# Will this change to a Trainium2 kernel pass its check?

The kernel runs 3 model parts in a row (cnx2, whispe, mpt1b) on the 8 cores of one Trainium2 chip. It is written with Tile and Bass and kept as a source tree under src/, which a build step joins into one file. The check builds it, runs it in the instruction-level simulator with the race detector on, and compares the outputs with a reference. The source before the change passes.

## The change

~~~diff
--- a/src/cnx2/conv.py
+++ b/src/cnx2/conv.py
@@ -14,7 +14,7 @@
             marks = {}
             for j in range(TAPS):
                 out, tap = t["diag"][:, k * TAPS + j, :], t["cols1"][:, COL_TAPS + j * 8 + k:COL_TAPS + j * 8 + k + 1]
-                if j < 4:
+                if j < 4 - k % 2:
                     marks[0] = dve.mark(nc.vector.tensor_scalar_mul(out, ident[:], tap))
                 elif j < 6:
                     marks[1] = act.mark(nc.scalar.activation(out, ident[:], ACT.Copy, scale=tap))
@@ -28,7 +28,7 @@
             ps = bank[:]
             for k in range(4):
                 at = (4 * half + k) * 128
-                m = nc.tensor.matmul(ps[:, k * WINDOW:(k + 1) * WINDOW], t["xw"][:, at:at + 128], t["move"][:, :], start=True, stop=True)
+                m = nc.tensor.matmul(ps[:, k * WINDOW:(k + 1) * WINDOW], t["xw"][:, at:at + 128], t["move"][:124, :], start=True, stop=True)
             m = pe.mark(m)
             lane, copy = ((act, nc.scalar.copy), (dve, nc.vector.tensor_copy))[half]
             lane.wait(m)
--- a/src/cnx2/plan.py
+++ b/src/cnx2/plan.py
@@ -9,7 +9,7 @@
     "xT0": ("s1", 0, [128, 4, 102], BF), "xT1": ("s1", 832, [128, 4, 102], BF), "z1": ("s1", 1664, [96, 1024], BF),
     "hs1a": ("s1", 3712, [128, 4, 96], BF), "hs1b": ("s1", 4480, [128, 4, 96], BF),
     "xr1": ("s1", 5248, [96, 1024], BF), "ls1": ("s1", 7296, [128, 1024], BF),
-    "rows1": ("s1", 9344, [72, 128], BF), "move": ("s1", 9600, [124, 102], BF), "move32": ("s1", 11040, [124, 102], F32),
+    "rows1": ("s1", 9344, [72, 128], BF), "move": ("s1", 9600, [128, 102], BF), "move32": ("s1", 11040, [128, 102], F32),
     "junk1": ("s1", 9856, [128, 384], BF),
     "st1": ("s1", 10624, [96, 2, 6], F32), "mv1": ("s1", 10688, [96, 2], F32), "rs1": ("s1", 10720, [96, 1], F32),
     "nm1": ("s1", 10752, [96, 1], F32), "sq1": ("s1", 10784, [128, 8], F32), "size1": ("s1", 10816, [128, 4], F32),
--- a/src/common/consts.py
+++ b/src/common/consts.py
@@ -16,8 +16,8 @@
     "brows": ("const", 4576, [128, 1024], BF), "power": ("const", 6624, [128, 2], F32),
 }
 def window_table():
-    r, i, j = np.arange(8)[:, None, None], np.arange(124)[None, :, None], np.arange(102)[None, None, :]
-    return (92 * r + i == 96 * r - 3 + j).astype(np.float32)
+    r, i, j = np.arange(8)[:, None, None], np.arange(128)[None, :, None], np.arange(102)[None, None, :]
+    return ((92 * r + i == 96 * r - 3 + j) & (i < 124)).astype(np.float32)
 def identities(nc, t):
     make_identity(nc, t["ident"][:])
     nc.vector.memset(t["ones"][:], 1.0)
--- a/src/common/warm.py
+++ b/src/common/warm.py
@@ -1,7 +1,7 @@
-def warm(g, n, bank, data):
+def warm(g, n, bank, data, by="ident"):
     t, L, nc = g.t, g.lanes, g.nc
     with L.section(f"warm{L.pe.n}") as done:
         for i in range(n):
-            m = nc.tensor.matmul(bank[:], t["ident"][:], data[:, 0, :512], start=True, stop=True)
-        done(L.pe.mark(m), t["ident"], data, bank)
+            m = nc.tensor.matmul(bank[:], t[by][:], data[:, :512] if len(data.shape) == 2 else data[:, 0, :512], start=True, stop=True)
+        done(L.pe.mark(m), t[by], data, bank)
 
--- a/src/schedule.py
+++ b/src/schedule.py
@@ -28,7 +28,9 @@
     nc, t, st = g.nc, g.t, g.stream
     st.issue("load.window", load1.window(g))
     st.issue("load.vectors1", load1.vectors(g), queue=nc.scalar)
+    act_table(g, ACT.Gelu_apprx_tanh)
     consts.identities(nc, t)
+    warm(g, 8, g.banks[5], t["brows"], by="ones")
     st.issue("load.up1", load1.up_weights(g))
     g.K, g.V = load3.cache(g, "K"), load3.cache(g, "V")
     g.wo2, g.mlp2, g.w3 = load2.out_weights(g), load2.mlp(g), load3.weights(g)
@@ -41,7 +43,7 @@
         flip(g, c, (b[3 + c % 2 * 2], b[4 + c % 2 * 2]))
     columns(g, "2", t["rows2"], config2.N_COLS, b[7], t["cols2"])
     warm(g, 4, b[7], t["wup1a"])
-    st.issue("load.down1", load1.down_weights(g) + g.K[3:5] + load1.residual(g) + load2.qkv_weights(g) + g.wo2[:1], after=[t["h1b"]])
+    st.issue("load.down1", load1.down_weights(g) + g.K[3:5] + load1.residual(g) + load2.qkv_weights(g), after=[t["h1b"]])
     consts.selections(g.nc, t)
     fold(g)
     up(g)
@@ -55,7 +57,7 @@
         down(g, c)
         send(g, c)
     down(g, 3)
-    st.issue("load.V1", g.V[1:2], after=[t["yr12"]])
+    st.issue("load.V1", g.V[1:2] + g.wo2[:1], after=[t["yr12"]])
     merge(g, False)
 def enter_whispe(g):
     t, b, st = g.t, g.banks, g.stream
@@ -71,12 +73,12 @@
     warm(g, 6, b[7], t["wdn1"])
     st.issue("load.o2", g.wo2[1:] + g.mlp2[:1] + load3.vectors(g), after=[t["h2b"]])
     qkv(g)
-    g.root.collect("y0", t["y0"], 4)
 def first_rows(g):
     t, b, st = g.t, g.banks, g.stream
     scores, biggest, soft, weigh, value, keep = (
         (lambda q, f=f: f(g, q)) for f in (attend.scores, attend.biggest, attend.soft, attend.weigh, attend.value, attend.keep))
     scores(0), biggest(0), soft(0), scores(1), scores(2), weigh(0), biggest(1), value(0), keep(0)
+    g.root.collect("y0", t["y0"], 4)
     st.issue("load.w3", g.mlp2[1:] + g.w3, after=[t["rmixA"]])
     soft(1), biggest(2), scores(3)
     for q in range(1, 7):
@@ -91,19 +93,18 @@
             keep(q - 2)
         if q == 4:
             oproj(g, True, b[0])
+    pair_norm(g, "_A", b[0][:], t["zA"], b[0], config2.EPS, keep=t["x2A"])
     act_table(g, ACT.Gelu_apprx_tanh)
-    pair_norm(g, "_A", b[0][:], t["zA"], b[0], config2.EPS, keep=t["x2A"])
     weigh(7), value(6), keep(5)
     to_channels(g, "whispe.chanA", t["zA"], (b[0], b[3]), (t["hAa"], t["hAb"]), (t["cols2"], config2.COL_GM), config2.COL_BM)
     value(7), keep(6), keep(7)
     mlp_first.up_down(g, b[0], b[2:4])
-    merge(g, True)
     columns(g, "3", t["rows3"], 16, b[3], t["cols3"])
     qkv3.slope_bias(g)
     clear_weights(g)
+    oproj(g, False, b[4])
     mlp_first.owned(g, b[0])
     st.issue("load.V", g.V[2:] + load3.out_weights(g), after=[t["rsA"]])
-    oproj(g, False, b[4])
     pair_norm(g, "_B", b[4][:], t["zB"], b[4], config2.EPS, keep=t["x2B"])
     to_channels(g, "whispe.chanB", t["zB"], b[5:7], (t["hsBa"], t["hsBb"]), (t["cols2"], config2.COL_GM), config2.COL_BM)
     for c in "ab":
@@ -112,29 +113,30 @@
 def next_token(g):
     t, b = g.t, g.banks
     pair_norm(g, "_3", t["y1A"][:], t["z3"], t["y1A"], config3.EPS)
-    act_table(g, ACT.Exp)
     qkv3.channels(g, b[1:3])
     qkv3.qkv(g, b[0], b[3])
-    scores(g, b[1], b[2])
-    mix(g, b[0], b[3], b[6])
-    g.root.collect("y0B", t["y0B"], 4)
-    act_table(g, ACT.Gelu_apprx_tanh)
     mlp.up(g, 0, b[4])
     mlp.up(g, 1, b[5])
-    out3.residual(g, b[1:3])
+    act_table(g, ACT.Exp)
+    scores(g, b[1], b[2])
+    act_table(g, ACT.Gelu_apprx_tanh)
+    mlp.up(g, 2, b[4])
+    mix(g, b[0], b[3], b[6])
+    mlp.up(g, 3, b[5])
+    mlp.down(g, 0, (b[2], b[4]))
+    mlp.down(g, 1, (b[5], b[7]))
+    out3.residual(g, (b[1], b[3]))
     out3.project(g, b[0])
-    mlp.up(g, 2, b[4])
-    mlp.up(g, 3, b[5])
+    mlp.down(g, 2, (b[2], b[4]))
+    mlp.down(g, 3, (b[5], b[7]))
+    out3.finish(g)
+    merge(g, True)
+    g.root.collect("y0B", t["y0B"], 4)
     g.root.store("y0", g.outs[0])
-    g.root.store("y0B", g.outs[0])
-    out3.finish(g)
-    mlp.down(g, 0, b[3:5])
-    mlp.down(g, 1, b[5:7])
-    mlp.down(g, 2, b[3:5])
-    mlp.down(g, 3, b[5:7])
     for c in range(2):
         mlp.total(g, c, b[c])
         g.root.store(f"y1{c}", g.outs[1])
+    g.root.store("y0B", g.outs[0])
 def act_table(g, func):
     with g.lanes.section(f"table.{func.name}"):
         g.lanes.act.mark(g.nc.scalar.preload_act_table(func))
--- a/src/whispe/attend.py
+++ b/src/whispe/attend.py
@@ -54,7 +54,7 @@
         dst = t["mixT"][:, 4 * (q % 2):4 * (q % 2) + 4, q // 2, :]
         done(L.dve.mark(nc.vector.tensor_scalar(dst, out[:, :64].rearrange("p (r i) -> p r i", i=16), bias, None, ALU.add)), t["mixT"], out, t["cols2"])
     if q == 0:
-        g.ex.gather(t["rmixA"][:], t["mixA"][:], "R p q -> S p R q")
+        g.ex.gather(t["rmixA"][:], t["mixA"][:], "R p q -> S p R q", alone=True)
     if q == 7:
         g.ex.scatter(t["rmix"][:], t["mixT"][:].rearrange("p s t i -> p (s t i)"), "R p (S c) -> S p R c")
 
~~~

## Review

No result has been printed before this one. The change touches conv.py, the tile plan, the window table, warm, the order of sections in schedule.py, and the exchange in attend.py. Which order of sections does schedule.py hold before the change, from its first line to line 80?

~~~text
$ cat -n src/schedule.py | sed -n '1,80p'
1	from src.cnx2 import load as load1
2	from src.cnx2.conv import conv
3	from src.cnx2.down import down, send
4	from src.cnx2.fold import fold
5	from src.cnx2.grn import scale, sizes
6	from src.cnx2.merge import merge
7	from src.cnx2.norm import norm
8	from src.cnx2.up import up
9	from src.common import consts
10	from src.common.consts import ACT
11	from src.common.norm import pair_norm
12	from src.common.transpose import columns, to_channels
13	from src.common.warm import warm
14	from src.mpt1b import config as config3, load as load3, out as out3, qkv as qkv3
15	from src.mpt1b.cache import flip
16	from src.mpt1b.mix import clear_weights, mix
17	from src.mpt1b.scores import scores
18	from src.whispe import attend, config as config2, load as load2, mlp, mlp_first
19	from src.whispe.oproj import oproj
20	from src.whispe.qkv import qkv
21	def run(g):
22	    begin(g)
23	    layer_1(g)
24	    enter_whispe(g)
25	    first_rows(g)
26	    next_token(g)
27	def begin(g):
28	    nc, t, st = g.nc, g.t, g.stream
29	    st.issue("load.window", load1.window(g))
30	    st.issue("load.vectors1", load1.vectors(g), queue=nc.scalar)
31	    consts.identities(nc, t)
32	    st.issue("load.up1", load1.up_weights(g))
33	    g.K, g.V = load3.cache(g, "K"), load3.cache(g, "V")
34	    g.wo2, g.mlp2, g.w3 = load2.out_weights(g), load2.mlp(g), load3.weights(g)
35	    st.issue("load.K0", g.K[:3] + load2.vectors(g) + load2.bias_rows(g))
36	def layer_1(g):
37	    t, b, st = g.t, g.banks, g.stream
38	    conv(g)
39	    norm(g)
40	    for c in range(3):
41	        flip(g, c, (b[3 + c % 2 * 2], b[4 + c % 2 * 2]))
42	    columns(g, "2", t["rows2"], config2.N_COLS, b[7], t["cols2"])
43	    warm(g, 4, b[7], t["wup1a"])
44	    st.issue("load.down1", load1.down_weights(g) + g.K[3:5] + load1.residual(g) + load2.qkv_weights(g) + g.wo2[:1], after=[t["h1b"]])
45	    consts.selections(g.nc, t)
46	    fold(g)
47	    up(g)
48	    sizes(g)
49	    flip(g, 3, (b[3], b[4]))
50	    flip(g, 4, (b[5], b[6]))
51	    st.issue("load.K5", g.K[5:] + g.V[:1], after=[t["allp1"]])
52	    scale(g)
53	    act_table(g, ACT.Exp)
54	    for c in range(3):
55	        down(g, c)
56	        send(g, c)
57	    down(g, 3)
58	    st.issue("load.V1", g.V[1:2], after=[t["yr12"]])
59	    merge(g, False)
60	def enter_whispe(g):
61	    t, b, st = g.t, g.banks, g.stream
62	    pair_norm(g, "_2", b[6][:], t["z2"], b[6], config2.EPS, keep=t["y0"])
63	    to_channels(g, "whispe.enter", t["z2"], b[3:5], (t["hs2a"], t["hs2b"]), (t["cols2"], config2.COL_GA), config2.COL_BA)
64	    for c in "ab":
65	        g.ex.gather(t["h2" + c][:], t["hs2" + c][:], "R p k c -> S p k R c", alone=(c == "b"))
66	    for h in range(2):
67	        g.ex.gather(t["yA"][:, h, :], t["y0"][64 * h:64 * h + 16, :], "R i c -> S (R i) c")
68	    send(g, 3)
69	    for c in range(5, 8):
70	        flip(g, c, (b[3 + c % 2 * 2], b[4 + c % 2 * 2]))
71	    warm(g, 6, b[7], t["wdn1"])
72	    st.issue("load.o2", g.wo2[1:] + g.mlp2[:1] + load3.vectors(g), after=[t["h2b"]])
73	    qkv(g)
74	    g.root.collect("y0", t["y0"], 4)
75	def first_rows(g):
76	    t, b, st = g.t, g.banks, g.stream
77	    scores, biggest, soft, weigh, value, keep = (
78	        (lambda q, f=f: f(g, q)) for f in (attend.scores, attend.biggest, attend.soft, attend.weigh, attend.value, attend.keep))
79	    scores(0), biggest(0), soft(0), scores(1), scores(2), weigh(0), biggest(1), value(0), keep(0)
80	    st.issue("load.w3", g.mlp2[1:] + g.w3, after=[t["rmixA"]])
~~~

The lines gave the order from begin to first_rows line 80. Plan changes raise move and move32 to 128 rows, which touches space shared by s1 tiles. Which tiles and offsets does src/cnx2/plan.py hold?

~~~text
$ cat -n src/cnx2/plan.py | sed -n '1,60p'
1	from src.cnx2.config import CHUNKS
2	from src.common.consts import BF, F32
3	PLAN = {
4	    "wup1a": ("wa", 0, [128, 4, 512], BF), "wup1b": ("wa", 4096, [128, 4, 512], BF), "wdn1": ("wa", 8192, [128, 4, 1024], BF),
5	    "xw": ("hd", 0, [124, 1024], BF), "hid1a": ("hd", 2048, [128, 4, 384], BF), "hid1b": ("hd", 5120, [128, 4, 384], BF),
6	    "diag": ("d", 0, [128, 56, 128], BF),
7	    **{f"{n}1{c}": (region, 2048 * tiles[0], [128, len(tiles), 1024], BF) for n, region in (("yp", "d"), ("yr", "yr")) for c, tiles in enumerate(CHUNKS)},
8	    "h1a": ("h1", 0, [128, 8, 4, 96], BF), "h1b": ("h1", 6144, [128, 8, 4, 96], BF),
9	    "xT0": ("s1", 0, [128, 4, 102], BF), "xT1": ("s1", 832, [128, 4, 102], BF), "z1": ("s1", 1664, [96, 1024], BF),
10	    "hs1a": ("s1", 3712, [128, 4, 96], BF), "hs1b": ("s1", 4480, [128, 4, 96], BF),
11	    "xr1": ("s1", 5248, [96, 1024], BF), "ls1": ("s1", 7296, [128, 1024], BF),
12	    "rows1": ("s1", 9344, [72, 128], BF), "move": ("s1", 9600, [124, 102], BF), "move32": ("s1", 11040, [124, 102], F32),
13	    "junk1": ("s1", 9856, [128, 384], BF),
14	    "st1": ("s1", 10624, [96, 2, 6], F32), "mv1": ("s1", 10688, [96, 2], F32), "rs1": ("s1", 10720, [96, 1], F32),
15	    "nm1": ("s1", 10752, [96, 1], F32), "sq1": ("s1", 10784, [128, 8], F32), "size1": ("s1", 10816, [128, 4], F32),
16	    "part1": ("s1", 10848, [128, 1], F32), "allp1": ("s1", 10880, [128, 8], F32), "tot1": ("s1", 10912, [128, 4], F32),
17	    "inv1": ("s1", 10944, [128, 1], F32), "sc1": ("s1", 10976, [128, 4], F32), "gs1": ("s1", 11008, [128, 4], F32),
18	    "y0": ("s2", 0, [128, 512], BF), "y0B": ("s2", 1024, [64, 512], BF),
19	}
20	ARRIVALS = ("h1a", "h1b", "allp1", "yr10", "yr11", "yr12", "yr13")
~~~

The plan puts move at s1 9600 with 102 columns of BF and move32 at s1 11040; the change alters partition counts alone, with xw left at 124 rows. How does src/main.py build g, its tiles, banks, moves and lanes?

~~~text
$ cat -n src/main.py | sed -n '1,70p'
1	from contextlib import ExitStack
2	from types import SimpleNamespace
3	from src.cnx2 import plan as plan1
4	from src.common import consts
5	from src.common.arena import Arena
6	from src.common.exchange import GROUPS, Exchange
7	from src.common.order import Lanes
8	from src.common.root import Root
9	from src.common.stream import Stream
10	from src.mpt1b import plan as plan3
11	from src.schedule import run
12	from src.whispe import plan as plan2
13	ALL = ("core_a", "core_b", "hbm")
14	def input_shard_spec():
15	    cols, rows, vec = (None, ALL), (ALL, None), (ALL,)
16	    return {
17	        "cnx2_w_up0": cols, "cnx2_b_up0": vec, "cnx2_grn0": vec, "cnx2_w_down0": rows,
18	        "whispe_w_q": cols, "whispe_b_q": vec, "whispe_w_k": cols, "whispe_b_k": vec, "whispe_w_v": cols, "whispe_b_v": vec,
19	        "whispe_w_up": cols, "whispe_b_up": vec, "whispe_w_down": rows,
20	        "mpt1b_w_q": cols, "mpt1b_w_k": cols, "mpt1b_w_v": cols, "mpt1b_slope": vec,
21	        "mpt1b_k_past": (None, ALL, None, None), "mpt1b_v_past": (None, ALL, None, None),
22	    }
23	def tile_stack_cnx2_whispe_mpt1b_kernel(tc, ins, outs):
24	    nc = tc.nc
25	    with ExitStack() as stack:
26	        arena = Arena(nc, stack)
27	        t = {}
28	        for plan in (consts.PLAN, plan1.PLAN, plan2.PLAN, plan3.PLAN):
29	            t.update(arena.place_all(plan))
30	        g = SimpleNamespace(
31	            nc=nc, tc=tc, ins=ins, outs=outs, t=t, banks=arena.banks, lanes=Lanes(tc), stream=Stream(tc),
32	            pid=nc.sync.partition_id(), moves=nc.inline_tensor(consts.window_table(), name="moves"),
33	        )
34	        g.root = Root(g)
35	        stack.enter_context(tc.manual_schedule())
36	        arrivals = [t[n][:] for n in plan1.ARRIVALS + plan2.ARRIVALS + plan3.ARRIVALS] + g.root.arrivals()
37	        g.ex = Exchange(stack.enter_context(tc.collective(replica_groups=GROUPS, shared_outs=arrivals, sems=32)))
38	        run(g)
~~~

main.py line 35 enters manual_schedule and line 37 opens a collective with 32 semaphores over arrivals. The next concern is memory shared by tiles whose last readers move. The reordered token steps use mpt1b tiles. Which regions and offsets does src/mpt1b/plan.py give?

~~~text
$ cat -n src/mpt1b/plan.py | sed -n '1,18p'
1	from src.common.consts import BF, F32
2	from src.mpt1b.config import CHUNKS, PER
3	PLAN = {
4	    **{f"K{c}": ("ks", 4096 * c, [128, PER, 2, 128], BF) for c in range(CHUNKS)},
5	    **{f"V{c}": ("ks", 4096 * c, [128, PER, 2, 128], BF) for c in range(CHUNKS)},
6	    **{f"KT{c}": ("kt", 4096 * c, [128, PER, 2, 2, 64], BF) for c in range(CHUNKS)},
7	    "wq3": ("wa", 0, [128, 16, 256], BF), "wk3": ("wa", 8192, [128, 16, 256], BF), "wv3": ("d", 0, [128, 16, 256], BF),
8	    "wo3": ("yr", 0, [128, 16, 2, 128], BF),
9	    "rmix3": ("h1", 8192, [128, 8, 128], BF), "ry2": ("hd", 0, [128, 8, 128], BF),
10	    "z3": ("s1", 0, [128, 512], BF),
11	    "h3la": ("s1", 1024, [128, 4, 64], BF), "h3lb": ("s1", 1536, [128, 4, 64], BF), "h3ha": ("s1", 2048, [128, 4, 64], BF), "h3hb": ("s1", 2560, [128, 4, 64], BF),
12	    "qT3": ("s1", 3072, [128, 128], BF), "prod3": ("s1", 3328, [128, 128], F32), "vT3": ("s1", 3840, [128, 128], F32),
13	    "S3": ("s1", 4352, [128, 128], F32), "T3": ("s1", 4864, [128, 129], F32), "P3": ("s1", 5408, [128, 128], BF),
14	    "D3": ("s1", 5920, [128, 128], BF), "mix3": ("s1", 6176, [128, 128], BF), "pT3": ("s1", 11584, [128, 2, 64, 2], BF),
15	    "o3": ("s1", 6432, [128, 128], BF), "y1r": ("s1", 6944, [128, 1024], BF), "y2": ("s1", 8992, [128, 1024], BF),
16	    "rows3": ("s1", 11264, [16, 128], BF), "mx3": ("s1", 11520, [128, 1], F32), "sm3": ("s1", 11552, [128, 1], F32),
17	}
18	ARRIVALS = ("rmix3", "ry2")
~~~

The mpt1b plan puts wo3 at yr 0, where plan1 puts yr1 tiles, and y1r, y2, o3 and mix3 over the s1 span of xr1 and ls1. merge(g, True) moves behind these. Which tiles does src/cnx2/merge.py read and write?

~~~text
$ cat -n src/cnx2/merge.py | sed -n '1,20p'
1	from src.cnx2.config import CHUNKS
2	def merge(g, rest):
3	    t, L, nc, b = g.t, g.lanes, g.nc, g.banks
4	    pe, act, dve, pool = L.all
5	    rows, at, chunks, bank = (32, 64, (3,), b[7]) if rest else (64, 0, (0, 1, 2), b[6])
6	    with L.section("cnx2.merge" + "B" * rest) as done:
7	        half = [(bank[rows * h:rows * h + rows, :], slice(512 * h, 512 * h + 512)) for h in range(2)]
8	        for out, cols in half:
9	            nc.tensor.matmul(out, t["ident"][:96, at:at + rows], t["xr1"][:, cols], start=True, stop=False)
10	        for out, cols in half:
11	            nc.tensor.matmul(out, t["pick"][:, 0, :rows], t["brows"][:, cols], start=False, stop=False)
12	        for c in chunks:
13	            for n, tile in enumerate(CHUNKS[c]):
14	                for out, cols in half:
15	                    mm = nc.tensor.matmul(out, t["sel"][:, tile, :rows], t[f"yr1{c}"][:, n, cols], start=False, stop=(tile in (3, 5)))
16	        m = pe.mark(mm)
17	        done(m, bank, t["ident"], t["xr1"], t["pick"], t["brows"], t["sel"], *(t[f"yr1{c}"] for c in chunks))
18	        if rest:
19	            act.wait(m)
20	            done(act.mark(nc.scalar.copy(t["y0B"][:], bank[:64, :])), bank, t["y0B"])
~~~

merge.py lines 9 and 15 read xr1 and yr13 on PE. xr1 spans s1 5248 to 7296, since 1024 BF columns take 2048 bytes, and plan3 puts P3 at 5408, D3 at 5920, mix3 at 6176, o3 at 6432 and y1r at 6944. How does src/common/arena.py place tiles that share bytes?

~~~text
$ cat -n src/common/arena.py | sed -n '1,34p'
1	from concourse import mybir
2	SIZE = 212480
3	REGIONS, _at = {}, 0
4	for _name, _bytes in (
5	    ("const", 8192),
6	    ("wa", 16384),
7	    ("wb", 38912),
8	    ("ks", 32768),
9	    ("kt", 32768),
10	    ("d", 14336),
11	    ("h1", 12288),
12	    ("hd", 8192),
13	    ("yr", 12288),
14	    ("s1", 12544),
15	    ("s2", 23808),
16	):
17	    REGIONS[_name] = (_at, _bytes)
18	    _at += _bytes
19	assert _at <= SIZE, _at
20	class Arena:
21	    def __init__(self, nc, stack):
22	        self.nc = nc
23	        stack.enter_context(nc.sbuf_tensor("arena", [128, SIZE], mybir.dt.uint8))
24	        self.base = nc.sbuf_base - SIZE
25	        self.banks = [stack.enter_context(nc.psum_tensor(f"bank{i}", [128, 512], mybir.dt.float32)) for i in range(8)]
26	    def place(self, name, region, at, shape, dtype):
27	        size = mybir.dt.size(dtype)
28	        for n in shape[1:]:
29	            size *= n
30	        start, room = REGIONS[region]
31	        assert at % 32 == 0 and at + size <= room, (name, at, size, room)
32	        return self.nc.alloc_sbuf_tensor_at(name, shape, dtype, offset=self.base + start + at)
33	    def place_all(self, plan):
34	        return {n: self.place(n, *where) for n, where in plan.items()}
~~~

arena.py line 32 places each tile at a fixed offset in one arena, so tiles that share bytes are views on the same memory and nothing in arena.py preserves xr1. The next question is whether the steps now ahead of merge(g, True) write these bytes. Which tiles does src/mpt1b/mix.py write?

~~~text
$ cat -n src/mpt1b/mix.py | sed -n '1,34p'
1	from src.common.consts import ALU, BF
2	from src.mpt1b.config import PER
3	def clear_weights(g):
4	    with g.lanes.section("mpt1b.clear") as done:
5	        done(g.lanes.pool.mark(g.nc.gpsimd.memset(g.t["pT3"][:], 0.0)), g.t["pT3"])
6	def mix(g, b_p, b_d, b_m):
7	    t, L, nc = g.t, g.lanes, g.nc
8	    pe, act, dve, pool = L.all
9	    caches, pT = [t[f"V{c}"] for c in range(8)], t["pT3"]
10	    with L.section("mpt1b.mix") as done:
11	        ps = b_p[:].bitcast(BF)
12	        for q in range(2):
13	            for h in range(2):
14	                hp = slice(64 * h, 64 * h + 64)
15	                m = nc.tensor.transpose(ps[hp, 64 * q:64 * q + 64], t["P3"][hp, 64 * q:64 * q + 64], t["ident"][hp, hp])
16	        m = pe.mark(m)
17	        done(m, t["P3"])
18	        for h, (lane, copy) in enumerate(((dve, nc.vector.tensor_copy), (act, nc.scalar.copy))):
19	            hp = slice(64 * h, 64 * h + 64)
20	            lane.wait(m)
21	            done(lane.mark(copy(pT[hp, :, :, h], ps[hp, :128].rearrange("p (q b) -> p q b", q=2))), pT, b_p)
22	        m_p = (dve, dve.n), (act, act.n)
23	        dve.wait(pe.mark(nc.tensor.matmul(b_d[:, :128], t["ones"][:], t["D3"][:], start=True, stop=True)))
24	        m_new = dve.mark(nc.vector.tensor_tensor(t["vT3"][:], t["vT3"][:], b_d[:, :128], ALU.mult))
25	        pe.wait(*m_p)
26	        for b in range(64):
27	            for q in range(2):
28	                m = nc.tensor.matmul(b_m[:, 2 * b:2 * b + 2], caches[b // PER][:, b % PER, q, :], pT[:, q, b, :], start=(q == 0), stop=(q == 1))
29	        m = pe.mark(m)
30	        done(m, *caches, pT, t["ones"], t["D3"], t["ident"], b_p, b_d, b_m)
31	        dve.wait(m, m_new)
32	        by_head = lambda a: a.rearrange("p (h b) -> p h b", h=2)
33	        done(dve.mark(nc.vector.tensor_tensor(by_head(t["mix3"][:]), by_head(t["vT3"][:]), b_m[:, :128].rearrange("p (b h) -> p h b", h=2), ALU.add)), t["mix3"], t["vT3"], b_d, b_m)
34	    g.ex.gather(t["rmix3"][:], t["mix3"][:], "R p c -> S p R c")
~~~

mix.py line 33 writes mix3 at s1 6176 to 6432, which lies inside xr1, before the moved merge reads xr1 on PE. Whether this ends as a bad read, wrong values or a refusal depends on the libraries. Which pages under docs say what the simulator does with reads of SBUF that overlapping tensors have overwritten?

~~~text
$ grep -rnE '(uninitiali[sz]ed|unwritten|overlapping|overlap(s)? (in|on|with) (bytes|memory|SBUF)|another tensor|alloc_sbuf_tensor_at|stale|clobber)' docs
(library or docs, not printed)
~~~

02-tile.md line 154 said that, outside a critical body and at its edges, Tile orders accesses to tensors that alloc_sbuf_tensor_at placed on shared bytes under different names as it orders overlapping accesses to a single tensor. The write of mix3 and the read of xr1 lie in different sections, so a race between them is unlikely. What does a read through the older name yield: which lines of lib speak of aliases or of reads of released tensors?

~~~text
$ grep -rnE '(reads? (of )?(freed|released|dead|uninit|garbage|poison)|[Pp]oison|use.after.(free|release)|no longer (holds|owns|live)|now (holds|belongs|owned)|shadow_mem|ShadowMem|shadow memory|written_by|last_writer|wrong tensor)' lib/concourse
(library or docs, not printed)
~~~

The lines showed ShadowMemory at bass_interp.py line 72, but not what a read through an older alias meets. Which lines of the stub for the interpreter describe ShadowMemory and its checks on reads?

~~~text
$ grep -rnE '(class \w*Shadow|check_read|mark_written|tensor_id|alloc_id|memset_id|memloc|memory_location|Memory(Access|Read)|read_mem|unaccessed)' lib/concourse/bass_interp_rust.pyi
(library or docs, not printed)
~~~

The grep pointed to class ShadowMemory at line 446 of bass_interp_rust.pyi. The class of failure depends on whether that shadow tracks which tensor wrote the bytes. What do lines 440 to 500 state of its reads and writes?

~~~text
$ cat -n lib/concourse/bass_interp_rust.pyi | sed -n '440,500p'
(library or docs, not printed)
~~~

Lines 461 to 463 of the stub state that, with check_uninitialized_reads at its default of True, a read raises when its bytes were last written through another tensor, so a read of xr1 over mix3 would raise. Is xr1 filled again before the moved merge, and which yr1 tiles form chunk 3 beside wo3?

~~~text
$ grep -rnE 'xr1|CHUNKS =|yr1|"wo3"|"y1r"|"o3"|"P3"|"y2"' src
src/mpt1b/mix.py:15:                m = nc.tensor.transpose(ps[hp, 64 * q:64 * q + 64], t["P3"][hp, 64 * q:64 * q + 64], t["ident"][hp, hp])
src/mpt1b/mix.py:17:        done(m, t["P3"])
src/mpt1b/config.py:4:CHUNKS = 8
src/mpt1b/plan.py:8:    "wo3": ("yr", 0, [128, 16, 2, 128], BF),
src/mpt1b/plan.py:13:    "S3": ("s1", 4352, [128, 128], F32), "T3": ("s1", 4864, [128, 129], F32), "P3": ("s1", 5408, [128, 128], BF),
src/mpt1b/plan.py:15:    "o3": ("s1", 6432, [128, 128], BF), "y1r": ("s1", 6944, [128, 1024], BF), "y2": ("s1", 8992, [128, 1024], BF),
src/mpt1b/scores.py:6:    S, T, P, D, mx, sm = (t[n] for n in ("S3", "T3", "P3", "D3", "mx3", "sm3"))
src/mpt1b/load.py:16:    return [(g.t["wo3"], [(g.t["wo3"][:, k:k + 8, q, :], src[q][:, k:k + 8, :]) for k in (0, 8) for q in range(2)])]
src/mpt1b/out.py:9:            done(act.mark(nc.scalar.copy(t["y1r"][:, 512 * h:512 * h + 512], banks[h][:])), t["y1r"], banks[h])
src/mpt1b/out.py:17:                m = nc.tensor.matmul(bank[64 * q:64 * q + 64, :128], t["rmix3"][:, k // 2, (k % 2) * 64:(k % 2) * 64 + 64], t["wo3"][:, k, q, :], start=(k == 0), stop=(k == 15))
src/mpt1b/out.py:19:        done(m, t["rmix3"], t["wo3"], bank)
src/mpt1b/out.py:21:        done(dve.mark(nc.vector.tensor_copy(t["o3"][:], bank[:, :128])), t["o3"], bank)
src/mpt1b/out.py:22:    g.ex.gather(t["ry2"][:], t["o3"][:], "R p c -> S p R c")
src/mpt1b/out.py:29:            done(lane.mark(add(t["y2"][:, cols], t["ry2"][:, 4 * h:4 * h + 4, :].rearrange("p r c -> p (r c)"), t["y1r"][:, cols], ALU.add)), t["y2"], t["ry2"], t["y1r"])
src/mpt1b/out.py:31:        nc.sync.dma_start(out=g.outs[2][:, 1024 * q:1024 * q + 1024], in_=t["y2"][64 * q:64 * q + 64, :])
src/cnx2/down.py:21:    g.ex.scatter(g.t[f"yr1{c}"][:], g.t[f"yp1{c}"][:], "R (S i) t c -> S (R i) t c", sizes={"i": 16})
src/cnx2/config.py:6:CHUNKS = ((0, 1), (2,), (3,), (4, 5))
src/cnx2/merge.py:9:            nc.tensor.matmul(out, t["ident"][:96, at:at + rows], t["xr1"][:, cols], start=True, stop=False)
src/cnx2/merge.py:15:                    mm = nc.tensor.matmul(out, t["sel"][:, tile, :rows], t[f"yr1{c}"][:, n, cols], start=False, stop=(tile in (3, 5)))
src/cnx2/merge.py:17:        done(m, bank, t["ident"], t["xr1"], t["pick"], t["brows"], t["sel"], *(t[f"yr1{c}"] for c in chunks))
src/cnx2/plan.py:11:    "xr1": ("s1", 5248, [96, 1024], BF), "ls1": ("s1", 7296, [128, 1024], BF),
src/cnx2/plan.py:20:ARRIVALS = ("h1a", "h1b", "allp1", "yr10", "yr11", "yr12", "yr13")
src/cnx2/load.py:22:    return [(t["xr1"], [(t["xr1"][16 * k:16 * k + 16, :], own[k]) for k in range(6)])]
src/schedule.py:58:    st.issue("load.V1", g.V[1:2], after=[t["yr12"]])
~~~

config.py line 6 gives chunk 3 as tiles 4 and 5, so yr13 starts at yr 8192 where wo3 ends, and load.py line 22 is the one fill of xr1 in the list. Tile orders such aliases outside a critical body and at its edges (02-tile.md line 154), and the write of mix3 and the late read of xr1 lie in different sections. By default such a read raises (stub lines 461 to 463). Does the run of the changed kernel stop on the bytes of xr1 in cnx2.mergeB?

## Verdict

1. The change moves merge(g, True) from first_rows to a late place in next_token, behind mix, out3 and mlp.down and ahead of the last collect, totals and stores.
2. merge.py line 9 reads xr1[:96] on PE; xr1 spans s1 5248 to 7296 (1024 columns of 2 bytes). Before, it ran ahead of next_token, so mix3, o3 and y1r, which next_token writes, came after it.
3. Now mix.py line 33 writes mix3 at 6176 to 6432, and out.py lines 9 and 21 write y1r from 6944 and o3 from 6432; mix3 and o3 lie inside xr1, and y1r begins inside it and runs past its end. load.py line 22 is its one fill, issued in layer_1. arena.py line 32 keeps no copy.
4. Tile orders aliases outside a critical body and at its edges (02-tile.md line 154), and these accesses lie in different sections, so a race is unlikely; by default a read of bytes last written through another tensor raises (stub lines 461 to 463). This fires.
5. yr13 starts at yr 8192 (tiles 4 and 5), where wo3 ends: closed.
6. move grows in partitions alone, and xw with move[:124] match at 124: closed.
7. For alone=True on the gather of rmixA, the engines ahead of each peer's send were not read; a deadlock there stays open. The moved collects were not traced to every queue, also open.
8. The bad read of xr1 weighs most.

Forecast: bad read.

## The check

~~~text
tile_stack_cnx2_whispe_mpt1b.py: 37 modules, 1164 lines
E   concourse.bass_interp.WorkerFailure: Worker process crashed during simulation: 1 (exit code 1), 2 (exit code 1), 3 (exit code 1), 4 (exit code 1), 6 (exit code 1), 7 (exit code 1), 8 (exit code 1)
E   Worker 1 raised RuntimeError: Attempt to read data for sbuf tensor timed_kernel/xr1_137 (id: 50) accessed memory that's potentially conflicting with
E     - timed_kernel/T3_260 (debug: Some(OpDebugInfo(OpDebugInfoData { op_name: None, tensorizer_id: None, filename: Some("tile_stack_cnx2_whispe_mpt1b.py"), lineno: Some(35), bass_funcname: Some("common_arena__Arena.place"), kernel_name: Some("test_tile_stack_cnx2_whispe_mpt1b:timed_kernel"), 
E     - timed_kernel/P3_261 (debug: Some(OpDebugInfo(OpDebugInfoData { op_name: None, tensorizer_id: None, filename: Some("tile_stack_cnx2_whispe_mpt1b.py"), lineno: Some(35), bass_funcname: Some("common_arena__Arena.place"), kernel_name: Some("test_tile_stack_cnx2_whispe_mpt1b:timed_kernel"), 
E     - timed_kernel/D3_262 (debug: Some(OpDebugInfo(OpDebugInfoData { op_name: None, tensorizer_id: None, filename: Some("tile_stack_cnx2_whispe_mpt1b.py"), lineno: Some(35), bass_funcname: Some("common_arena__Arena.place"), kernel_name: Some("test_tile_stack_cnx2_whispe_mpt1b:timed_kernel"), 
E     - timed_kernel/mix3_263 (debug: Some(OpDebugInfo(OpDebugInfoData { op_name: None, tensorizer_id: None, filename: Some("tile_stack_cnx2_whispe_mpt1b.py"), lineno: Some(35), bass_funcname: Some("common_arena__Arena.place"), kernel_name: Some("test_tile_stack_cnx2_whispe_mpt1b:timed_kernel"), 
E    [len(self.mem_ids) = 183]
E   caused by RuntimeError: in instruction I-2937: OpDebugInfo(OpDebugInfoData { op_name: None, tensorizer_id: None, filename: Some("tile_stack_cnx2_whispe_mpt1b.py"), lineno: Some(340), bass_funcname: Some("cnx2_merge__merge"), kernel_name: Some("test_tile_stack_cnx2_whispe_mpt1b:timed_kernel"), 
E   (The other workers' errors are in this exception's `raised`, and on stderr.)
1 failed
~~~

## Finding the cause

The run stopped in cnx2_merge__merge: the read of xr1 met bytes of T3, P3, D3 and mix3. In region d, diag takes 14336 bytes, yp1 six tiles of 2048 to 12288, hid2 ends at 12288, so 12288 to 14336 holds diag alone. How does src/common/stream.py order a load such as that of xr1 behind its after tiles?

~~~text
$ cat -n src/common/stream.py | sed -n '1,22p'
1	class Stream:
2	    DEPTH = 40
3	    def __init__(self, tc):
4	        self.tc, self.nc = tc, tc.nc
5	        self.ring = [tc.alloc_semaphore(f"load{i}") for i in range(self.DEPTH)]
6	        self.gate, self.next = tc.alloc_semaphore("gate"), 0
7	    def _slot(self):
8	        self.next += 1
9	        return self.ring[(self.next - 1) % self.DEPTH]
10	    def issue(self, name, loads, after=(), queue=None):
11	        queue, table = queue or self.nc.sync, {}
12	        assert len(loads) <= self.DEPTH
13	        with self.tc.tile_critical(name=name, done=table):
14	            if after:
15	                queue.keepalive_nop([queue.lower_ap(t[:]) for t in after])
16	                queue.nop().then_inc(self.gate, 1)
17	                table[(self.gate, 1)] = [t[:] for t in after]
18	            for tensor, parts in loads:
19	                slot = self._slot()
20	                for out, src in parts:
21	                    queue.dma_start(out=out, in_=src).then_inc(slot, 16)
22	                table[(slot, 16 * len(parts))] = [tensor[:]]
~~~

stream.py lines 14 to 21 hold load.down1 behind h1b and leave its writes to Tile's ordering of aliases. The late merge uses bank 7 and the new steps use banks 1, 3 and 0 for out3. Which engines and banks do residual, project and finish in src/mpt1b/out.py use, and does a bank stay open there?

~~~text
$ cat -n src/mpt1b/out.py | sed -n '1,31p'
1	from src.common.consts import ALU
2	def residual(g, banks):
3	    t, L, nc = g.t, g.lanes, g.nc
4	    pe, act, dve, pool = L.all
5	    with L.section("mpt1b.residual") as done:
6	        for h in range(2):
7	            m = pe.mark(nc.tensor.matmul(banks[h][:], t["selrow"][:, h, :], t["y1A"][:], start=True, stop=True))
8	            act.wait(m)
9	            done(act.mark(nc.scalar.copy(t["y1r"][:, 512 * h:512 * h + 512], banks[h][:])), t["y1r"], banks[h])
10	        done(m, t["selrow"], t["y1A"], *banks)
11	def project(g, bank):
12	    t, L, nc = g.t, g.lanes, g.nc
13	    pe, act, dve, pool = L.all
14	    with L.section("mpt1b.project") as done:
15	        for k in range(16):
16	            for q in range(2):
17	                m = nc.tensor.matmul(bank[64 * q:64 * q + 64, :128], t["rmix3"][:, k // 2, (k % 2) * 64:(k % 2) * 64 + 64], t["wo3"][:, k, q, :], start=(k == 0), stop=(k == 15))
18	        m = pe.mark(m)
19	        done(m, t["rmix3"], t["wo3"], bank)
20	        dve.wait(m)
21	        done(dve.mark(nc.vector.tensor_copy(t["o3"][:], bank[:, :128])), t["o3"], bank)
22	    g.ex.gather(t["ry2"][:], t["o3"][:], "R p c -> S p R c")
23	def finish(g):
24	    t, L, nc = g.t, g.lanes, g.nc
25	    pe, act, dve, pool = L.all
26	    with L.section("mpt1b.finish") as done:
27	        for h, (lane, add) in enumerate(((dve, nc.vector.tensor_tensor), (pool, nc.gpsimd.tensor_tensor))):
28	            cols = slice(512 * h, 512 * h + 512)
29	            done(lane.mark(add(t["y2"][:, cols], t["ry2"][:, 4 * h:4 * h + 4, :].rearrange("p r c -> p (r c)"), t["y1r"][:, cols], ALU.add)), t["y2"], t["ry2"], t["y1r"])
30	    for q in range(2):
31	        nc.sync.dma_start(out=g.outs[2][:, 1024 * q:1024 * q + 1024], in_=t["y2"][64 * q:64 * q + 64, :])
~~~

out.py closes its PSUM groups by stop in the matmuls at lines 7 and 17, so residual and project leave no bank open. In region d the plans leave bytes 12288 to 14336 to diag, which conv.py reads at line 41. Does the check pass once xr1 lies there and the late merge stays where the change put it?

The message names a read of xr1 in cnx2_merge__merge whose bytes T3, P3, D3 and mix3 had replaced. plan.py line 11 puts xr1 at s1 5248 to 7296; mpt1b plan.py lines 13 and 14 put T3 at 4864 to 5380 (129 columns of 4 bytes), P3 at 5408, D3 at 5920 and mix3 at 6176. The change moved merge(g, True) from first_rows to next_token behind scores and mix, so these tiles are written before merge.py line 9 reads xr1. In region d, diag ends at 14336 (56 times 128 times 2 bytes), the six yp1 tiles and hid2 end at 12288, and wv3 at 8192. The load of xr1 follows h1b, after diag's use in conv, so 2048 bytes at d 12288 hold xr1 until the late merge.

~~~diff
--- a/src/cnx2/plan.py
+++ b/src/cnx2/plan.py
@@ -8,7 +8,7 @@
     "h1a": ("h1", 0, [128, 8, 4, 96], BF), "h1b": ("h1", 6144, [128, 8, 4, 96], BF),
     "xT0": ("s1", 0, [128, 4, 102], BF), "xT1": ("s1", 832, [128, 4, 102], BF), "z1": ("s1", 1664, [96, 1024], BF),
     "hs1a": ("s1", 3712, [128, 4, 96], BF), "hs1b": ("s1", 4480, [128, 4, 96], BF),
-    "xr1": ("s1", 5248, [96, 1024], BF), "ls1": ("s1", 7296, [128, 1024], BF),
+    "xr1": ("d", 12288, [96, 1024], BF), "ls1": ("s1", 7296, [128, 1024], BF),
     "rows1": ("s1", 9344, [72, 128], BF), "move": ("s1", 9600, [128, 102], BF), "move32": ("s1", 11040, [128, 102], F32),
     "junk1": ("s1", 9856, [128, 384], BF),
     "st1": ("s1", 10624, [96, 2, 6], F32), "mv1": ("s1", 10688, [96, 2], F32), "rs1": ("s1", 10720, [96, 1], F32),
~~~

The check likely passes: the late merge finds xr1 as loaded, the load waits for diag through Tile's alias order, and the new order of the change stays. A further fault in the moved collects or the blocking wait for rmixA is possible but less likely.

~~~text
tile_stack_cnx2_whispe_mpt1b.py: 37 modules, 1164 lines
Relative error of output 0 in the simulator: 2.859e-03
Relative error of output 1 in the simulator: 4.534e-03
Relative error of output 2 in the simulator: 5.890e-03
1 passed
~~~

## Why

The change moves merge(g, True) in src/schedule.py from first_rows to next_token, behind scores and mix. merge.py line 9 reads xr1, which src/cnx2/plan.py placed at s1 5248 to 7296. src/mpt1b/plan.py places T3, P3, D3 and mix3 on bytes of that span, so by the late read they had replaced part of xr1. The failed run names these four tiles as potentially conflicting with a read of xr1 in cnx2_merge__merge. With xr1 alone moved to d 12288 and the late merge kept, the check passed, which bears out the cause.

In these runs the read of xr1 in merge(g, True) failed where tiles sharing its bytes were written between the load of xr1 and that read, and held where no such write fell between them, as in the source before the change.

Read before the verdict: src/schedule.py:1-80, src/cnx2/plan.py:1-60, src/main.py:1-70, src/mpt1b/plan.py:1-18, src/cnx2/merge.py:1-20, src/common/arena.py:1-34, src/mpt1b/mix.py:1-34, lib/concourse/bass_interp_rust.pyi:440-500.
